# Will this change to a Trainium2 kernel pass its check?

The kernel runs 3 model parts in a row (nomic, lumina, bloom560) on the 8 cores of one Trainium2 chip. It is written with Tile and Bass and kept as a source tree under src/, which a build step joins into one file. The check builds it, runs it in the instruction-level simulator with the race detector on, and compares the outputs with a reference. The source before the change passes.

## The change

~~~diff
--- a/src/common/rope.py
+++ b/src/common/rope.py
@@ -3,27 +3,28 @@
     out = []
     for key, src in (("cos", cos), ("sin", sin)):
         nat = arena.tile(f"{tag}_{key}_nat", [P, tokens // P, 32], BF)
-        out.append(stream.load(nat, [(nat[:], src.rearrange("(t p) e -> p t e", p=P))], queue))
+        out.append(stream.load(nat, [(nat[:], src.rearrange("(p r) e -> p r e", p=P))], queue))
     return out
 def turn_tables(nc, arena, consts, tag, tables, pairs=False):
     out = []
     for key, nat in zip(("cos", "sin"), tables):
-        tiles = nat.shape[1]
-        wide = arena.tile(f"{tag}_{key}_wide", [P, tiles, P], BF)
+        near = nat.shape[1]
+        wide = arena.tile(f"{tag}_{key}_wide", [P, near, P], BF)
         if not pairs:
             dst = wide[:].rearrange("p t (r e) -> p t r e", e=32)
-            nc.scalar.copy(dst, nat[:].unsqueeze(2).to_broadcast([P, tiles, 4, 32]))
+            nc.scalar.copy(dst, nat[:].unsqueeze(2).to_broadcast([P, near, 4, 32]))
         else:
             for h in range(2):
                 dst = wide[:, :, h * 64 : h * 64 + 64].rearrange("p t (e r) -> p t e r", r=2)
-                nc.scalar.copy(dst, nat[:].unsqueeze(3).to_broadcast([P, tiles, 32, 2]))
-        table = arena.tile(f"{tag}_{key}", [P, tiles * P], BF)
-        for t0 in range(0, tiles, 8):
-            n = min(8, tiles - t0)
+                nc.scalar.copy(dst, nat[:].unsqueeze(3).to_broadcast([P, near, 32, 2]))
+        table = arena.tile(f"{tag}_{key}", [P, near * P], BF)
+        home = table[:].rearrange("q (p r) -> q r p", r=near)
+        for r0 in range(0, near, 8):
+            n = min(8, near - r0)
             ps = arena.bank("vec", [P, n, P], BF)
-            for t in range(n):
-                nc.tensor.transpose(ps[:, t, :], wide[:, t0 + t, :], consts.ident)
-            nc.vector.tensor_copy(table[:, t0 * P : (t0 + n) * P], ps[:].rearrange("p t n -> p (t n)"))
+            for r in range(n):
+                nc.tensor.transpose(ps[:, r, :], wide[:, r0 + r, :], consts.ident)
+            nc.vector.tensor_copy(home[:, r0 : r0 + n, :], ps[:])
         out.append(table)
     return out
 def turn(nc, arena, consts_turn, tag, raw, cos, sin, n):
--- a/src/lumina/plan.py
+++ b/src/lumina/plan.py
@@ -9,7 +9,7 @@
     *[Buf(f"l_{k}_wide", TILES * 256, "n.mix", "n.mix") for k in ("cos", "sin")],
     *[Buf(f"l_{k}", TOKENS * 2, "n.mix", "n.mix") for k in ("cos", "sin")],
     Buf("l_cond", CHUNKS * 2, "n.in", "n.att"),
-    Buf("l_wmod", 2 * 3 * MOD_COLS * 256, "n.in", "n.qkv"),
+    Buf("l_wmod", 2 * 3 * MOD_COLS * 256, "n.in", "n.mix"),
     Buf("l_mymod", MOD_COLS * 4, "n.in", "n.mix"),
     Buf("l_modrow", 512, "n.in", "n.mix"),
     Buf("l_modrows", 512, "n.in", "n.ffn"),
--- a/src/nomic/inputs.py
+++ b/src/nomic/inputs.py
@@ -12,12 +12,12 @@
     return tiles
 def load_heads(arena, stream, ins):
     raw = arena.tile("n_wqkv", [P, 3, CHUNKS, 192], BF)
-    parts = [(raw[:, i], ins[f"nomic_w_{k}"].rearrange("(c p) n -> p c n", p=P)) for i, k in enumerate("qkv")]
+    parts = [(raw[:, i], ins[f"nomic_w_{k}"].rearrange("(p c) n -> p c n", p=P)) for i, k in enumerate("qkv")]
     return stream.load(raw, parts, "scalar")
 def turn_x(nc, arena, consts, tiles, xt, t):
     ps = arena.bank("xt", [P, CHUNKS, P], BF)
     for c in range(CHUNKS):
-        nc.tensor.transpose(ps[:, c, :], tiles[t][:, c * P : (c + 1) * P], consts.ident)
+        nc.tensor.transpose(ps[:, c, :], tiles[t][:, c::CHUNKS], consts.ident)
     project.evacuate(nc, t, xt[:, :, t * P : (t + 1) * P], ps[:])
 def select_heads(nc, consts, raw, sel, i):
     own = sel[:, i, :, 0:64]
--- a/src/nomic/mix.py
+++ b/src/nomic/mix.py
@@ -4,7 +4,8 @@
 def project_mix(nc, ps, mix, wo):
     for n0, n in ((0, 512), (512, 256)):
         for r in range(8):
-            nc.tensor.matmul(ps[:, n0 : n0 + n], mix[:, r, :], wo[:, r, n0 : n0 + n], start=r == 0, stop=r == 7)
+            last = nc.tensor.matmul(ps[:, n0 : n0 + n], mix[:, r, :], wo[:, r, n0 : n0 + n], start=r == 0, stop=r == 7)
+    return last
 def first_norm(nc, arena, consts, tag, ps, x, cols, rows):
     n = x.shape[0]
     z = arena.tile(tag + "_z", [n, DIM], F32)
--- a/src/nomic/qkv.py
+++ b/src/nomic/qkv.py
@@ -37,7 +37,7 @@
             out = self.q[1][0:64, at : at + n]
             self.nc.vector.tensor_scalar(out, self.both[64:128, lo : lo + n], mask[64:128, 0:1], None, ALU.mult)
             self.nc.vector.scalar_tensor_tensor(out, self.both[64:128, hi : hi + n], mask[64:128, 1:2], out, ALU.mult, ALU.add)
-    def run(self, tiles, raw, tables, between):
+    def run(self, tiles, raw, tables):
         turn = lambda span: [inputs.turn_x(self.nc, self.arena, self.consts, tiles, self.xt, t) for t in span]
         select = lambda i: inputs.select_heads(self.nc, self.consts, raw, self.sel, i)
         turn(range(4))
@@ -53,7 +53,6 @@
         self.project(1, 2)
         self.rotate(1, 1)
         self.project(0, 0)
-        between()
         self.rotate(1, 2)
         self.project(0, 1)
         self.rotate(0, 0)
--- a/src/schedule.py
+++ b/src/schedule.py
@@ -49,33 +49,34 @@
             tiles = n_inputs.load_x(nc, arena, stream, ins)
             raw = n_inputs.load_heads(arena, stream, ins)
             tables = n_inputs.load_tables(arena, stream, ins)
-            n_cols = n_inputs.load_columns(nc, arena, consts, ins)
-            l_vecs = l_mod.load_vectors(nc, arena, consts, ins)
             own_mod = l_mod.OwnPart(nc, arena, stream, ins)
             own_mod.load()
             wo = n_weights.out_page(stream, ins)
             pages = stream_mod.Pages(n_weights.mlp_pages(stream, ins))
             pages.load(8)
-            own_mod.load()
         with scope("n_qkv"), tc.manual_schedule(engines={ENG.PE, ENG.Activation, ENG.DVE}):
             heads = n_qkv.Heads(nc, arena, consts)
-            heads.run(tiles, raw, tables, lambda: own_mod.multiply(l_vecs, (0, 1)))
+            heads.run(tiles, raw, tables)
         with scope("n_in"):
             own, own_rest = n_inputs.load_own(nc, arena, consts, ins)
             n_rows = n_inputs.load_rows(nc, arena, ins)
+            n_cols = n_inputs.load_columns(nc, arena, consts, ins)
+            l_vecs = l_mod.load_vectors(nc, arena, consts, ins)
         with scope("n_att"):
             recv = n_attend.attend(nc, tc, arena, pipe, consts, heads.q, heads.k, heads.xt, heads.sel)
-        with scope("l_mod"):
-            own_mod.multiply(l_vecs, (2, 3))
-            every = own_mod.share(tc, consts, l_vecs)
         with scope("n_mix"):
             main, rest = recv[:, :, 0 : n_config.MAIN], recv[:, :, n_config.MAIN :]
             ps, ps_rest = arena.bank("acc6", [128, 1024]), arena.bank("r_acc", [n_config.REST, 1024])
             n_mix.project_mix(nc, ps, main, wo)
-            n_mix.project_mix(nc, ps_rest, rest, wo)
+            last = n_mix.project_mix(nc, ps_rest, rest, wo)
             blocks = pages.load()
             x1t, x1 = n_mix.first_norm(nc, arena, consts, "n", ps[:, : n_config.DIM], own[:], n_cols, n_rows)
             xr1t, xr1 = n_mix.first_norm(nc, arena, consts, "nr", ps_rest[:, : n_config.DIM], own_rest[:], n_cols, n_rows)
+        with scope("l_mod"), tc.issue_after(last.ins):
+            own_mod.multiply(l_vecs, (0, 1))
+            own_mod.load()
+            own_mod.multiply(l_vecs, (2, 3))
+            every = own_mod.share(tc, consts, l_vecs)
         with scope("n_ffn"):
             acc = arena.bank("acc6", [128, 1024])
             glu.run(nc, arena, "n", "n_glu", x1t, blocks, len(blocks), [(acc, slice(0, n_config.MAIN), 1)], n_config.DIM)
~~~

## Review

The change moves own_mod's two multiplications and second load behind n_mix, lengthens l_wmod to n.mix, and permutes the rope, head-weight and x layouts. What order do the phases in src/schedule.py have, and what follows n_mix?

~~~text
$ cat -n src/schedule.py | sed -n '1,80p'
1	import concourse.bass as bass
2	from src.banks import BANKS, STAGES
3	from src.bloom560 import attend as b_attend
4	from src.bloom560 import cache as b_cache
5	from src.bloom560 import inputs as b_inputs
6	from src.bloom560 import mlp as b_mlp
7	from src.bloom560 import plan as b_plan
8	from src.common import consts as consts_mod
9	from src.common import glu
10	from src.common import stream as stream_mod
11	from src.common.arena import Arena, Buf
12	from src.common.kinds import ENG
13	from src.common.gather import Gather
14	from src.common.pipe import Pipe
15	from src.lumina import attend as l_attend
16	from src.lumina import config as l_config
17	from src.lumina import fold as l_fold
18	from src.lumina import mix as l_mix
19	from src.lumina import mlp as l_mlp
20	from src.lumina import modulation as l_mod
21	from src.lumina import output as l_output
22	from src.lumina import normed as l_normed
23	from src.lumina import plan as l_plan
24	from src.lumina import qkv as l_qkv
25	from src.lumina import tables as l_tables
26	from src.lumina import weights as l_weights
27	from src.nomic import attend as n_attend
28	from src.nomic import config as n_config
29	from src.nomic import inputs as n_inputs
30	from src.nomic import mix as n_mix
31	from src.nomic import plan as n_plan
32	from src.nomic import qkv as n_qkv
33	from src.nomic import rest as n_rest
34	from src.nomic import weights as n_weights
35	PAGES = [Buf("page", stream_mod.PAGES * stream_mod.PAGE, "n.in", "l.ffn")]
36	def run(tc, ins, outs):
37	    nc = tc.nc
38	    scope = nc.named_scope
39	    with (
40	        tc.tile_pool(name="arena", bufs=1) as sbuf,
41	        tc.tile_pool(name="banks", bufs=1, space=bass.MemoryType.PSUM) as psum,
42	    ):
43	        bufs = consts_mod.BUFS + n_plan.BUFS + l_plan.BUFS + b_plan.BUFS + PAGES
44	        arena = Arena(tc, sbuf, psum, bufs, BANKS, STAGES)
45	        stream = stream_mod.Stream(tc, arena)
46	        consts = consts_mod.Consts(nc, arena)
47	        pipe = Pipe(tc, "att")
48	        with scope("n_in"):
49	            tiles = n_inputs.load_x(nc, arena, stream, ins)
50	            raw = n_inputs.load_heads(arena, stream, ins)
51	            tables = n_inputs.load_tables(arena, stream, ins)
52	            n_cols = n_inputs.load_columns(nc, arena, consts, ins)
53	            l_vecs = l_mod.load_vectors(nc, arena, consts, ins)
54	            own_mod = l_mod.OwnPart(nc, arena, stream, ins)
55	            own_mod.load()
56	            wo = n_weights.out_page(stream, ins)
57	            pages = stream_mod.Pages(n_weights.mlp_pages(stream, ins))
58	            pages.load(8)
59	            own_mod.load()
60	        with scope("n_qkv"), tc.manual_schedule(engines={ENG.PE, ENG.Activation, ENG.DVE}):
61	            heads = n_qkv.Heads(nc, arena, consts)
62	            heads.run(tiles, raw, tables, lambda: own_mod.multiply(l_vecs, (0, 1)))
63	        with scope("n_in"):
64	            own, own_rest = n_inputs.load_own(nc, arena, consts, ins)
65	            n_rows = n_inputs.load_rows(nc, arena, ins)
66	        with scope("n_att"):
67	            recv = n_attend.attend(nc, tc, arena, pipe, consts, heads.q, heads.k, heads.xt, heads.sel)
68	        with scope("l_mod"):
69	            own_mod.multiply(l_vecs, (2, 3))
70	            every = own_mod.share(tc, consts, l_vecs)
71	        with scope("n_mix"):
72	            main, rest = recv[:, :, 0 : n_config.MAIN], recv[:, :, n_config.MAIN :]
73	            ps, ps_rest = arena.bank("acc6", [128, 1024]), arena.bank("r_acc", [n_config.REST, 1024])
74	            n_mix.project_mix(nc, ps, main, wo)
75	            n_mix.project_mix(nc, ps_rest, rest, wo)
76	            blocks = pages.load()
77	            x1t, x1 = n_mix.first_norm(nc, arena, consts, "n", ps[:, : n_config.DIM], own[:], n_cols, n_rows)
78	            xr1t, xr1 = n_mix.first_norm(nc, arena, consts, "nr", ps_rest[:, : n_config.DIM], own_rest[:], n_cols, n_rows)
79	        with scope("n_ffn"):
80	            acc = arena.bank("acc6", [128, 1024])
~~~

Line 20 of src/schedule.py imports src/lumina/modulation.py as l_mod, which holds OwnPart. Which engines and tiles do load, multiply and share use?

~~~text
$ cat -n src/lumina/modulation.py | sed -n '1,80p'
1	from src.common import exchange, vectors
2	from src.common.kinds import ACT, ALU, BF, F32, P
3	from src.lumina.config import CHUNKS, DIM, GATE_A, GATE_M, MOD_COLS, SCALE_A, SCALE_M, SHIFT_A
4	def load_vectors(nc, arena, consts, ins):
5	    gq, gk = ins["lumina_g_qn"], ins["lumina_g_kn"]
6	    return vectors.columns(nc, arena, consts, "l_vec", [
7	        ("cond", ins["lumina_cond"].rearrange("a d -> (a d)")), ("b_mod", ins["lumina_b_mod"]),
8	        ("q", (gq, gq)), ("k", (gk, gk)), ("qk", (gq, gk)),
9	    ])
10	class OwnPart:
11	    def __init__(self, nc, arena, stream, ins):
12	        self.nc, self.arena, self.stream = nc, arena, stream
13	        self.src = ins["lumina_w_mod"].rearrange("(c p) n -> p c n", p=P)
14	        self.parts = []
15	    def load(self):
16	        for _ in range(2):
17	            c0 = 3 * len(self.parts)
18	            w = self.arena.tile("l_wmod", [P, 3, MOD_COLS * P], BF, bufs=2)
19	            self.parts.append(self.stream.load(w, [(w[:], self.src[:, c0 : c0 + 3, :])]))
20	    def multiply(self, vecs, parts):
21	        nc = self.nc
22	        if parts[0] == 0:
23	            self.cond = self.arena.tile("l_cond", [P, CHUNKS], BF)
24	            nc.scalar.activation(self.cond[:], vecs["cond"], ACT.Silu)
25	            self.ps = self.arena.bank("mod", [P, MOD_COLS])
26	        for i in parts:
27	            for m in range(MOD_COLS):
28	                for c in range(3):
29	                    k = 3 * i + c
30	                    nc.tensor.matmul(self.ps[:, m : m + 1], self.parts[i][:, c, m * P : (m + 1) * P], self.cond[:, k : k + 1],
31	                                     start=k == m == 0, stop=k == CHUNKS - 1 and m == MOD_COLS - 1)
32	    def share(self, tc, consts, vecs):
33	        nc, arena = self.nc, self.arena
34	        mine = arena.tile("l_mymod", [P, MOD_COLS], F32)
35	        nc.vector.tensor_tensor(mine[:], self.ps[:], vecs["b_mod"], ALU.add)
36	        turned = arena.bank("mod", [MOD_COLS, P])
37	        nc.tensor.transpose(turned[:], mine[:], consts.ident_f)
38	        row = arena.tile("l_modrow", [MOD_COLS, P], F32)
39	        nc.vector.tensor_copy(row[:], turned[:])
40	        every = nc.dram_tensor("l_mod_all", [8, MOD_COLS, P], F32)
41	        exchange.all_gather(tc, every[:, :, :], row[:], "R c p -> S R c p")
42	        return every.rearrange("r c p -> (r c) p")
43	def columns(nc, arena, consts, every):
44	    rows = arena.tile("l_modrows", [72, P], F32)
45	    nc.gpsimd.dma_start(out=rows[:], in_=every)
46	    ps = arena.bank("vec", [P, 72])
47	    nc.tensor.transpose(ps[:], rows[:], consts.ident_f[:72, :72])
48	    mod = arena.tile("l_mod", [P, 72], F32)
49	    nc.vector.tensor_copy(mod[:], ps[:])
50	    one = arena.tile("l_scale1", [P, 2, CHUNKS], F32)
51	    for i, at in enumerate((SCALE_A, SCALE_M)):
52	        nc.vector.tensor_scalar(one[:, i, :], mod[:, at : at + CHUNKS], 1.0, None, ALU.add)
53	    return mod, one[:, 0, :], one[:, 1, :]
54	def gates(nc, arena, every):
55	    out = []
56	    for key, at in (("a", GATE_A), ("m", GATE_M)):
57	        wide = arena.tile(f"l_gate_{key}", [P, DIM], BF)
58	        vec = every[at : at + CHUNKS, :].rearrange("c p -> (c p)")
59	        nc.gpsimd.dma_start(out=wide[:], in_=vec.partition_broadcast(P))
60	        out.append(wide)
61	    return out
62	def shift_low(nc, arena, mod):
63	    low = arena.tile("l_mod0b", [P, CHUNKS], BF)
64	    nc.vector.tensor_copy(low[:], mod[:, SHIFT_A : SHIFT_A + CHUNKS])
65	    wide = arena.tile("l_mod0w", [P, CHUNKS, P], BF)
66	    nc.scalar.copy(wide[:], low[:].unsqueeze(2).to_broadcast([P, CHUNKS, P]))
67	    return low, wide
~~~

The change lengthens l_wmod in src/lumina/plan.py from n.qkv to n.mix. Which lives do the other buffers of this plan have at n.att and n.mix?

~~~text
$ cat -n src/lumina/plan.py | sed -n '1,70p'
1	from src.common import attention, glu
2	from src.common.arena import Buf
3	from src.common.norm import row_bufs
4	from src.lumina.config import BLOCK, CHUNKS, COLS, DIM, HALF_CHUNKS, HEADS, LAG, MOD_COLS, TILES, TOKENS
5	BUFS = [
6	    Buf("l_vec_rows", 256, "n.in", "n.in"),
7	    Buf("l_vec", 24 * 4, "n.in", "l.qkv"),
8	    *[Buf(f"l_{k}_nat", TILES * 32 * 2, "n.mix", "n.mix") for k in ("cos", "sin")],
9	    *[Buf(f"l_{k}_wide", TILES * 256, "n.mix", "n.mix") for k in ("cos", "sin")],
10	    *[Buf(f"l_{k}", TOKENS * 2, "n.mix", "n.mix") for k in ("cos", "sin")],
11	    Buf("l_cond", CHUNKS * 2, "n.in", "n.att"),
12	    Buf("l_wmod", 2 * 3 * MOD_COLS * 256, "n.in", "n.qkv"),
13	    Buf("l_mymod", MOD_COLS * 4, "n.in", "n.mix"),
14	    Buf("l_modrow", 512, "n.in", "n.mix"),
15	    Buf("l_modrows", 512, "n.in", "n.ffn"),
16	    Buf("l_mod", 72 * 4, "n.in", "l.ffn"),
17	    *[Buf(f"l_gate_{k}", DIM * 2, "n.ffn", "l.out") for k in "am"],
18	    Buf("l_scale1", 2 * CHUNKS * 4, "n.in", "l.ffn"),
19	    Buf("l_mod0b", CHUNKS * 2, "n.mix", "n.ln2"),
20	    Buf("l_mod0w", CHUNKS * 256, "n.mix", "n.ln2"),
21	    *[Buf(f"l_w{h}", HALF_CHUNKS * 3 * COLS * 2, "n.mix", "n.ln2") for h in range(2)],
22	    Buf("l_wf", HALF_CHUNKS * 3 * COLS * 2, "n.ffn", "l.att"),
23	    Buf("l_fold", 2 * 3 * COLS * 4, "n.mix", "n.ln2"),
24	    Buf("l_bqk", 3 * 4, "n.ffn", "l.qkv"),
25	    Buf("l_bv", COLS * 2, "n.ffn", "l.att"),
26	    Buf("l_hat", HALF_CHUNKS * BLOCK * 2, "l.in", "l.in"),
27	    Buf("l_xn", HALF_CHUNKS * BLOCK * 2, "l.in", "l.qkv"),
28	    Buf("l_xall", 8 * HALF_CHUNKS * BLOCK * 2, "l.in", "l.att"),
29	    *[Buf(f"l_{k}{i}", 512 * 2, "l.qkv", "l.qkv") for k in ("raw", "sq", "ta", "tb", "nrm") for i in range(2)],
30	    *[Buf(f"l_rms{i}", 512 * 4, "l.qkv", "l.qkv") for i in range(2)],
31	    *[Buf(f"l_{k}_{g}", TOKENS * 2, "n.mix", "l.qkv") for k in ("cos", "sin") for g in ("q", "k", "qk")],
32	    Buf("l_gains", 4 * 2, "n.mix", "n.mix"),
33	    Buf("l_swapped", 4 * 4, "n.mix", "n.mix"),
34	    Buf("l_eps", 4, "n.in", "l.qkv"),
35	    *[Buf(f"l_{k}{h}", TOKENS * 2, "l.qkv", "l.att") for k in "qk" for h in range(HEADS)],
36	    Buf("l_v", TILES * HEADS * 256, "l.att", "l.att"),
37	    *attention.bufs(Buf, "l", TOKENS, TOKENS, "l.att", "l.att"),
38	    *[Buf(f"l_send{i}", 8 * BLOCK * 2, "l.att", "l.mix") for i in range(3)],
39	    *[Buf(f"l_recv{i}", 8 * BLOCK * 2, "l.att", "l.mix") for i in range(2)],
40	    Buf("l_pair", 4 * BLOCK * 2, "l.mix", "l.mix"),
41	    Buf("l_x2", DIM * 4, "l.mix", "l.out"),
42	    Buf("l_hat2", DIM * 2, "l.mix", "l.mix"),
43	    Buf("l_h2", CHUNKS * BLOCK * 2, "l.mix", "l.ffn"),
44	    Buf("l_h2both", 2 * CHUNKS * BLOCK * 2, "l.mix", "l.ffn"),
45	    Buf("l_part", DIM * 2, "l.ffn", "l.out"),
46	    Buf("l_parts", DIM * 2, "l.ffn", "l.out"),
47	    Buf("l_y", DIM * 2, "l.ffn", "b.in"),
48	    Buf("l_first", 8 * 16 * 2, "l.out", "b.in"),
49	    *glu.bufs(Buf, "l", 2 * BLOCK, LAG, "l.ffn", "l.ffn"),
50	    *row_bufs(Buf, "l_ln", "l.in", "l.mix"),
51	]
~~~

Those lines show l_cond ending at n.att in src/lumina/plan.py line 11, while the change would write and read it behind n_mix. The hazards are the shared bytes of l_cond, the moved n_cols and the mod bank. How does src/common/arena.py place buffers and banks, and what does it check?

~~~text
$ cat -n src/common/arena.py | sed -n '1,49p'
1	from typing import NamedTuple
2	from src.common.kinds import BANK, F32
3	class Buf(NamedTuple):
4	    name: str
5	    nbytes: int
6	    first: str
7	    last: str
8	class Banks(NamedTuple):
9	    first: int
10	    size: int
11	    slots: int
12	ORDERS = (
13	    lambda size, life: (-size,),
14	    lambda size, life: (-size * life,),
15	    lambda size, life: (-life, -size),
16	    lambda size, life: (-(size > 4096), -life, -size),
17	)
18	def layout(bufs, stages, limit):
19	    when = {s: i for i, s in enumerate(stages)}
20	    spans = [(b.name, -(-b.nbytes // 64) * 64, when[b.first], when[b.last]) for b in bufs]
21	    assert len({s[0] for s in spans}) == len(spans) and all(lo <= hi for _, _, lo, hi in spans)
22	    best, least = None, limit + 1
23	    for order in ORDERS:
24	        placed, top = [], 0
25	        for name, size, lo, hi in sorted(spans, key=lambda s: (order(s[1], s[3] - s[2] + 1), s)):
26	            spot = 0
27	            for start, end in sorted((s, s + n) for _, s, n, l, h in placed if l <= hi and h >= lo):
28	                if start - spot >= size:
29	                    break
30	                spot = max(spot, end)
31	            placed.append((name, spot, size, lo, hi))
32	            top = max(top, spot + size)
33	        if top < least:
34	            best, least = {name: spot for name, spot, *_ in placed}, top
35	    assert best is not None, f"the plan does not fit in {limit} bytes"
36	    return best
37	class Arena:
38	    def __init__(self, tc, sbuf, psum, bufs, banks, stages):
39	        self.tc, self.nc, self._sbuf, self._psum = tc, tc.nc, sbuf, psum
40	        self.at = layout(bufs, stages, tc.nc.sbuf_bytes_remaining - 1024)
41	        self.size = {b.name: b.nbytes for b in bufs}
42	        self.banks = banks
43	    def tile(self, name, shape, dtype, bufs=1):
44	        return self._sbuf.tile(list(shape), dtype, name=name, tag=name, bufs=bufs, offset=self.at[name])
45	    def bank(self, name, shape, dtype=F32):
46	        first, size, slots = self.banks[name]
47	        full = [*shape]
48	        return self._psum.tile(full, dtype, name=name, tag=f"{name}_{size}", bufs=slots, offset=first * BANK,
49	                               padded_shape=None)
~~~

src/common/arena.py lines 18 to 36 place buffers by size and stated life, and tile passes an explicit offset; an ended life may be shared with a later one. Which stages exist in src/banks.py, and which bank do mod, acc6, r_acc, xt and vec use?

~~~text
$ cat -n src/banks.py | sed -n '1,14p'
1	from src.common.arena import Banks
2	STAGES = ["n.in", "n.qkv", "n.att", "n.mix", "n.ffn", "n.ln2", "l.in", "n.rest", "l.qkv", "l.att", "l.mix", "l.ffn",
3	          "l.out", "b.in", "b.att", "b.mix", "b.ffn"]
4	BANKS = {
5	    "xt": Banks(0, 1, 2), "qk": Banks(2, 1, 2), "turn": Banks(4, 1, 2),
6	    "vec": Banks(7, 1, 1), "mod": Banks(6, 1, 1),
7	    **{f"{key}{i}": Banks(at + i, 1, 1) for key, at in (("ms", 0), ("qk", 2), ("turn", 4)) for i in range(2)},
8	    "score0": Banks(0, 2, 1), "score1": Banks(2, 2, 1), "st0": Banks(4, 1, 1), "st1": Banks(5, 1, 1),
9	    "mix0": Banks(6, 1, 1), "mix1": Banks(7, 1, 1),
10	    "acc6": Banks(0, 2, 1), "r_acc": Banks(2, 2, 1), "r_gate": Banks(4, 1, 1), "r_up": Banks(5, 1, 1), "turned": Banks(7, 1, 1),
11	    "n_glu": Banks(5, 1, 2), "acc": Banks(0, 3, 1), "acc_other": Banks(3, 3, 1), "glu": Banks(6, 1, 2),
12	    "kt": Banks(3, 1, 2), "bq": Banks(0, 1, 1), "bv": Banks(1, 1, 1), "bs": Banks(2, 1, 1), "bn": Banks(3, 1, 1),
13	    "bt": Banks(4, 1, 1), "bm": Banks(5, 1, 1), "stat": Banks(6, 1, 2),
14	}
~~~

src/banks.py places mod on bank 6, where mix0, glu, stat and one n_glu slot lie too, and vec, turned and mix1 on bank 7. Which lines of src/ take a bank from the arena?

~~~text
$ grep -rnE '\.bank\(' src
src/bloom560/inputs.py:39:        ps = arena.bank("vec", [P, 1])
src/bloom560/mlp.py:7:    ps = arena.bank("bq", [P, CHUNKS, TOKENS])
src/bloom560/mlp.py:19:    ps = arena.bank("bs", [P, HID_TILES, TOKENS])
src/bloom560/mlp.py:27:    ps = arena.bank("bq", [P, CHUNKS, TOKENS])
src/bloom560/mlp.py:39:    nat = arena.bank("bt", [TOKENS, CHUNKS, P], BF)
src/bloom560/cache.py:19:            ps = self.arena.bank("kt", [P, PARTS, P], BF)
src/bloom560/attend.py:11:    ps = arena.bank("bq", [P, 2, TOKENS])
src/bloom560/attend.py:14:    pv = arena.bank("bv", [TOKENS, P])
src/bloom560/attend.py:34:    past, new = arena.bank("bs", [P, PAST]), arena.bank("bn", [P, 1])
src/bloom560/attend.py:46:    pt = arena.bank("bt", [P, PARTS, P], BF)
src/bloom560/attend.py:56:    pnt = arena.bank("bn", [TOKENS, P], BF)
src/bloom560/attend.py:59:    mix = arena.bank("bm", [P, HEADS, 64])
src/bloom560/attend.py:68:    turned = arena.bank("bv", [P, TOKENS])
src/schedule.py:73:            ps, ps_rest = arena.bank("acc6", [128, 1024]), arena.bank("r_acc", [n_config.REST, 1024])
src/schedule.py:80:            acc = arena.bank("acc6", [128, 1024])
src/common/transpose.py:6:        ps = arena.bank(bank, [P, 6, n], BF)
src/common/norm.py:33:    total = arena.bank("stat", [P, n])
src/common/norm.py:42:    var = arena.bank("stat", [P, n])
src/common/rope.py:23:            ps = arena.bank("vec", [P, n, P], BF)
src/common/rope.py:30:    ps = arena.bank("turn", [P, n])
src/common/vectors.py:15:    ps = arena.bank("vec", [P, total], BF)
src/common/attention.py:19:        self.score = [arena.bank(f"score{i}", [P, 1024]) for i in range(2)]
src/common/attention.py:20:        self.st = [arena.bank(f"st{i}", [P, 512]) for i in range(2)]
src/common/attention.py:21:        self.mix = [arena.bank(f"mix{i}", [P, 512]) for i in range(2)]
src/common/glu.py:9:    ps = arena.bank(bank, [P, 2, n])
src/nomic/inputs.py:18:    ps = arena.bank("xt", [P, CHUNKS, P], BF)
src/nomic/rest.py:8:        a, b = arena.bank("r_gate", [P, 8, REST]), arena.bank("r_up", [P, 8, REST])
src/nomic/rest.py:21:    turned = arena.bank("r_gate", [P, CHUNKS, REST])
src/nomic/rest.py:28:    ps = arena.bank("r_acc", [REST, 1024])
src/nomic/qkv.py:21:        ps = self.arena.bank("qk", [P, w])
src/lumina/mix.py:9:    acc = arena.bank("acc", [P, DIM])
src/lumina/output.py:3:    ps = arena.bank("turned", [P, 8, 16], BF)
src/lumina/tables.py:12:    ps = arena.bank("vec", [P, 4])
src/lumina/mlp.py:11:    own, other = arena.bank("acc", [P, DIM]), arena.bank("acc_other", [P, DIM])
src/lumina/fold.py:19:    ps = arena.bank("vec", [P, 3])
src/lumina/fold.py:27:    ps = arena.bank("vec", [P, COLS])
src/lumina/qkv.py:17:        self.ps, self.ms, self.turn = ([arena.bank(f"{key}{i}", [P, 512]) for i in range(2)] for key in ("qk", "ms", "turn"))
src/lumina/modulation.py:25:            self.ps = self.arena.bank("mod", [P, MOD_COLS])
src/lumina/modulation.py:36:        turned = arena.bank("mod", [MOD_COLS, P])
src/lumina/modulation.py:46:    ps = arena.bank("vec", [P, 72])
~~~

src/common/attention.py lines 19 to 21 take mix0 and mix1. Does the attention of nomic use mix0, on the bank that mod occupies, and on which engines?

~~~text
$ cat -n src/nomic/attend.py | sed -n '1,54p'
1	from src.common import exchange, project
2	from src.common.attention import Attention, Block, halves
3	from src.common.kinds import ALU, BF, P
4	from src.nomic.config import BLOCK, CHUNKS, KEY_CHUNK, MAIN, QUERY_BLOCKS, REST, SCALE, SHARED_BLOCKS, TILES, TOKENS
5	def _own_store(send, q0, w):
6	    n = REST if q0 < 256 else MAIN
7	    if q0 < 256:
8	        out = send[:, q0 // REST : (q0 + w) // REST, MAIN:BLOCK]
9	    else:
10	        out = send[:, (q0 - 256) // MAIN : (q0 - 256 + w) // MAIN, 0:MAIN]
11	    cut = lambda x: x.rearrange("p (s n) -> p s n", n=n)
12	    return lambda vector, mix, inv: vector.tensor_tensor(out, cut(mix), cut(inv), ALU.mult)
13	def _shared_store(send, q0, mask):
14	    n, cols = (REST, slice(MAIN, BLOCK)) if q0 == 0 else (MAIN, slice(0, MAIN))
15	    good, _ = halves(False)
16	    cut = lambda x: x.rearrange("p (s n) -> p s n", n=n)
17	    def store(vector, mix, inv):
18	        for half in range(2):
19	            out, keep = send[good, 4 * half : 4 * half + 4, cols], mask[good, half : half + 1]
20	            last = vector.scalar_tensor_tensor(out, cut(mix), keep, cut(inv), ALU.mult, ALU.mult)
21	        return last
22	    return store
23	def _values(xt, sel, v, t0):
24	    n = min(4, TILES - t0)
25	    def fill(att, i):
26	        nc, pipe, ps = att.nc, att.pipe, att.mix[i % 2]
27	        pipe.wait("tensor", att.free.get(("mix", i % 2)))
28	        view = ps[:, : n * P].rearrange("p (t e) -> p t e", e=P)
29	        for t in range(n):
30	            tok = slice((t0 + t) * P, (t0 + t + 1) * P)
31	            last = project.accumulate(nc, view[:, t, :], ((xt[:, c, tok], sel[:, 2, c, :]) for c in range(CHUNKS)))
32	        pipe.wait("scalar", pipe.mark("tensor", last))
33	        nc.scalar.copy(v[:, t0 : t0 + n, 0, 0:64], view[:, :, 0:64])
34	        done = pipe.mark("scalar", nc.scalar.copy(v[:, t0 : t0 + n, 1, 64:128], view[:, :, 64:128]))
35	        att.free["mix", i % 2] = done
36	        return done
37	    return fill
38	def attend(nc, tc, arena, pipe, consts, q, k, xt, sel):
39	    send = [arena.tile("n_send0", [64, 8, BLOCK], BF), arena.tile("n_send1", [P, 8, BLOCK], BF)]
40	    v = arena.tile("n_v", [P, TILES, 2, 128], BF)
41	    nc.gpsimd.memset(v[:, :, 0, 64:128], 1.0)
42	    nc.gpsimd.memset(v[:, :, 1, 0:64], 1.0)
43	    att = Attention(arena, pipe, consts, "n", TOKENS, KEY_CHUNK, SCALE)
44	    own = [Block(q[0], k[0], lambda t: v[:, t, 0, :], q0, w, True, _own_store(send[0], q0, w), send[0]) for q0, w in QUERY_BLOCKS]
45	    both = [Block(q[1], k[1], lambda t: v[:, t, 1, :], q0, w, False, _shared_store(send[1], q0, consts.mask), send[1]) for q0, w in SHARED_BLOCKS]
46	    pipe.begin()
47	    with tc.tile_critical(name="n_att", done=pipe.done):
48	        att.run(own + both, [_values(xt, sel, v, t0) for t0 in range(0, TILES, 4)])
49	        pipe.close(att.tiles() + [(v, ("tensor", "scalar")), (xt, ("tensor",)), (sel, ("tensor",)),
50	                                  (consts.mask, ("vector",)), *[(x, ("tensor", "scalar")) for x in q], *[(x, ("tensor",)) for x in k]],
51	                   att.stored.values())
52	    recv = arena.tile("n_recv", [P, 8, BLOCK], BF)
53	    exchange.all_to_all(tc, [(recv[0:64], send[0][:]), (recv[64:128], send[1][64:128])], "R p S n -> S p R n")
54	    return recv
~~~

src/nomic/attend.py line 26 uses mix, so banks 6 and 7 go to mix0 and mix1. A further hazard opens: load_columns and load_vectors now trace after n_qkv, with the vec bank beside mix1. Which tiles and engines do those loads use in src/common/vectors.py?

~~~text
$ cat -n src/common/vectors.py | sed -n '1,24p'
1	from src.common.kinds import BF, F32, P
2	def columns(nc, arena, consts, name, vectors):
3	    spans, total = {}, 0
4	    for key, vec in vectors:
5	        rows = 1 if isinstance(vec, tuple) else vec.shape[0] // P
6	        spans[key] = (total, rows, vec)
7	        total += rows
8	    rows_t = arena.tile(name + "_rows", [total, P], BF)
9	    for start, rows, vec in spans.values():
10	        if isinstance(vec, tuple):
11	            for h, part in enumerate(vec):
12	                nc.gpsimd.dma_start(out=rows_t[start : start + 1, 64 * h : 64 * h + 64], in_=part.rearrange("(a e) -> a e", a=1))
13	        else:
14	            nc.gpsimd.dma_start(out=rows_t[start : start + rows, :], in_=vec.rearrange("(c p) -> c p", p=P))
15	    ps = arena.bank("vec", [P, total], BF)
16	    nc.tensor.transpose(ps[:], rows_t[:], consts.ident[:total, :total])
17	    cols = arena.tile(name, [P, total], F32)
18	    nc.vector.tensor_copy(cols[:], ps[:])
19	    return {key: cols[:, start : start + rows] for key, (start, rows, _) in spans.items()}
20	def repeated(nc, arena, name, vec, dtype=BF):
21	    n = vec.shape[0]
22	    out = arena.tile(name, [P, n], dtype)
23	    nc.gpsimd.dma_start(out=out[:], in_=vec.rearrange("(a n) -> a n", a=1).squeeze(0).partition_broadcast(P))
24	    return out
~~~

The rows tiles of the vectors carry their own plan lines. Which buffers of src/nomic/plan.py have lives at n.in, n.qkv and n.att, and how large are they?

~~~text
$ cat -n src/nomic/plan.py | sed -n '1,44p'
1	from src.common import attention, glu
2	from src.common.arena import Buf
3	from src.common.norm import row_bufs
4	from src.nomic.config import BLOCK, CHUNKS, DIM, HID_TILES, KEY_CHUNK, MAIN, REST, TILES, TOKENS
5	BUFS = [
6	    *[Buf(f"n_x{t}", 2 * DIM * 2, "n.in", "n.qkv") for t in range(0, TILES, 2)],
7	    Buf("n_xt", CHUNKS * TOKENS * 2, "n.in", "n.att"),
8	    Buf("n_own", DIM * 2, "n.att", "n.mix"),
9	    Buf("n_own_r", DIM * 2, "n.att", "n.rest"),
10	    Buf("n_vec_rows", 256, "n.in", "n.in"),
11	    Buf("n_vec", 12 * 4, "n.in", "n.rest"),
12	    *[Buf(f"n_row_{k}", DIM * 2, "n.att", "n.rest") for k in ("g_a", "b_a", "g_m", "b_m")],
13	    *[Buf(f"n_{k}_nat", TILES * 32 * 2, "n.in", "n.qkv") for k in ("cos", "sin")],
14	    *[Buf(f"n_{k}_wide", TILES * 256, "n.in", "n.qkv") for k in ("cos", "sin")],
15	    *[Buf(f"n_{k}", TOKENS * 2, "n.in", "n.qkv") for k in ("cos", "sin")],
16	    Buf("n_wqkv", 3 * CHUNKS * 192 * 2, "n.in", "n.qkv"),
17	    Buf("n_wsel", 3 * CHUNKS * 128 * 2, "n.in", "n.att"),
18	    *[Buf(f"n_{k}", 2 * 512 * 2, "n.qkv", "n.qkv") for k in ("raw", "ta", "tb")],
19	    Buf("n_qall", TOKENS * 2, "n.qkv", "n.qkv"),
20	    Buf("n_q0", TOKENS * 2, "n.qkv", "n.att"),
21	    Buf("n_q1", TOKENS, "n.qkv", "n.att"),
22	    Buf("n_k0", TOKENS * 2, "n.qkv", "n.att"),
23	    Buf("n_k1", TOKENS * 2, "n.qkv", "n.att"),
24	    Buf("n_v", TILES * 2 * 128 * 2, "n.att", "n.att"),
25	    *attention.bufs(Buf, "n", TOKENS, KEY_CHUNK, "n.att", "n.att"),
26	    *[Buf(f"n_send{i}", 8 * BLOCK * 2, "n.att", "n.mix") for i in range(2)],
27	    Buf("n_recv", 8 * BLOCK * 2, "n.att", "n.rest"),
28	    Buf("n_z", DIM * 4, "n.mix", "n.ln2"),
29	    Buf("n_hat", DIM * 2, "n.mix", "n.ln2"),
30	    Buf("n_x1t", CHUNKS * 256, "n.mix", "n.ffn"),
31	    Buf("n_x1", DIM * 4, "n.mix", "n.ln2"),
32	    Buf("n_y", DIM * 2, "n.ln2", "l.mix"),
33	    *glu.bufs(Buf, "n", MAIN, 1, "n.ffn", "n.ffn"),
34	    *row_bufs(Buf, "n_ln", "n.mix", "n.ln2"),
35	    Buf("nr_z", DIM * 4, "n.mix", "n.rest"),
36	    Buf("nr_hat", DIM * 2, "n.mix", "n.rest"),
37	    Buf("nr_x1t", CHUNKS * REST * 2, "n.mix", "n.rest"),
38	    Buf("nr_x1", DIM * 4, "n.mix", "n.rest"),
39	    Buf("nr_act", 2 * 8 * REST * 2, "n.rest", "n.rest"),
40	    Buf("nr_hid", HID_TILES * REST * 2, "n.rest", "n.rest"),
41	    Buf("nr_down", CHUNKS * REST * 4, "n.rest", "n.rest"),
42	    Buf("nr_y", DIM * 2, "n.rest", "l.qkv"),
43	    *row_bufs(Buf, "nr_ln", "n.mix", "n.rest"),
44	]
~~~

The layout permutations need the other side of nomic's inputs. How are x, the head weights, own rows and the columns laid out in src/nomic/inputs.py?

~~~text
$ cat -n src/nomic/inputs.py | sed -n '1,38p'
1	import concourse.bass as bass
2	from src.common import project, rope, vectors
3	from src.common.kinds import ALU, BF, P
4	from src.nomic.config import CHUNKS, DIM, MAIN, REST, SKIP, TILES, TOKENS
5	def load_x(nc, arena, stream, ins):
6	    src = ins["nomic_x"].rearrange("(t p) d -> p t d", p=P)
7	    tiles = []
8	    for t in range(0, TILES, 2):
9	        pair = arena.tile(f"n_x{t}", [P, 2, DIM], BF)
10	        stream.load(pair, [(pair[:], src[:, t : t + 2, :])])
11	        tiles += [pair[:, 0, :], pair[:, 1, :]]
12	    return tiles
13	def load_heads(arena, stream, ins):
14	    raw = arena.tile("n_wqkv", [P, 3, CHUNKS, 192], BF)
15	    parts = [(raw[:, i], ins[f"nomic_w_{k}"].rearrange("(c p) n -> p c n", p=P)) for i, k in enumerate("qkv")]
16	    return stream.load(raw, parts, "scalar")
17	def turn_x(nc, arena, consts, tiles, xt, t):
18	    ps = arena.bank("xt", [P, CHUNKS, P], BF)
19	    for c in range(CHUNKS):
20	        nc.tensor.transpose(ps[:, c, :], tiles[t][:, c * P : (c + 1) * P], consts.ident)
21	    project.evacuate(nc, t, xt[:, :, t * P : (t + 1) * P], ps[:])
22	def select_heads(nc, consts, raw, sel, i):
23	    own = sel[:, i, :, 0:64]
24	    nc.vector.tensor_scalar(own, raw[:, i, :, 0:64], consts.mask[:, 0:1], None, ALU.mult)
25	    nc.vector.scalar_tensor_tensor(own, raw[:, i, :, 64:128], consts.mask[:, 1:2], own, ALU.mult, ALU.add)
26	    nc.scalar.copy(sel[:, i, :, 64:128], raw[:, i, :, 128:192])
27	def load_own(nc, arena, consts, ins):
28	    x, pid = ins["nomic_x"], consts.pid
29	    main, rest = arena.tile("n_own", [P, DIM], BF), arena.tile("n_own_r", [REST, DIM], BF)
30	    nc.gpsimd.dma_start(out=main[:], in_=x[bass.ds(pid * MAIN + SKIP, MAIN), :])
31	    nc.gpsimd.dma_start(out=rest[:], in_=x[bass.ds(pid * REST, REST), :])
32	    return main, rest
33	def load_tables(arena, stream, ins):
34	    return rope.load_tables(arena, stream, "n", ins["nomic_cos"], ins["nomic_sin"], TOKENS, "scalar")
35	def load_columns(nc, arena, consts, ins):
36	    return vectors.columns(nc, arena, consts, "n_vec", [(k, ins["nomic_" + k]) for k in ("g_a", "b_a")])
37	def load_rows(nc, arena, ins):
38	    return {k: vectors.repeated(nc, arena, "n_row_" + k, ins["nomic_" + k]) for k in ("g_a", "b_a", "g_m", "b_m")}
~~~

src/nomic/inputs.py lines 15 and 20 both turn to the same index of d, so those two layouts agree if a stepped slice is taken. Open are the rows tiles, l_cond and the mod bank. The build of the queries and keys matters for engine order. Which PE, Activation and DVE order does heads.run pin, and which bank and tile does each step take in src/nomic/qkv.py?

~~~text
$ cat -n src/nomic/qkv.py | sed -n '1,64p'
1	from src.common import project, rope
2	from src.common.kinds import ALU, BF, P
3	from src.nomic import inputs
4	from src.nomic.config import CHUNKS, HALF, TILES, TOKENS
5	SPANS = ((0, 512), (512, 512), (1024, 256))
6	class Heads:
7	    def __init__(self, nc, arena, consts):
8	        self.nc, self.arena, self.consts = nc, arena, consts
9	        self.xt = arena.tile("n_xt", [P, CHUNKS, TOKENS], BF)
10	        self.sel = arena.tile("n_wsel", [P, 3, CHUNKS, 128], BF)
11	        self.k = [arena.tile(f"n_k{i}", [P, TOKENS], BF) for i in range(2)]
12	        self.q = [arena.tile("n_q0", [P, TOKENS], BF), arena.tile("n_q1", [P, HALF], BF)]
13	        self.both = arena.tile("n_qall", [P, TOKENS], BF)
14	        for tile in self.q + self.k:
15	            nc.gpsimd.memset(tile[64:128, :], 0.0)
16	        for tile in self.k:
17	            nc.gpsimd.memset(tile[64:65, :], 1.0)
18	        self.raw = {}
19	    def project(self, which, n):
20	        nc, (n0, w) = self.nc, SPANS[n]
21	        ps = self.arena.bank("qk", [P, w])
22	        project.accumulate(nc, ps[:], ((self.sel[:, which, c, :], self.xt[:, c, n0 : n0 + w]) for c in range(CHUNKS)))
23	        self.raw[which, n] = self.arena.tile("n_raw", [P, 512], BF, bufs=2)
24	        nc.scalar.copy(self.raw[which, n][:, :w], ps[:])
25	    def rotate(self, which, n):
26	        nc, (n0, w) = self.nc, SPANS[n]
27	        span = slice(n0, n0 + w)
28	        raw = self.raw[which, n][:, :w]
29	        a, b = rope.turn(nc, self.arena, self.consts.turn_half, "n", raw, self.cos[:, span], self.sin[:, span], w)
30	        homes = [x[0:64, span] for x in self.k] if which else [self.q[0][0:64, span], self.both[64:128, span]]
31	        for h, home in enumerate(homes):
32	            rows = slice(64 * h, 64 * h + 64)
33	            nc.vector.tensor_tensor(home, a[rows], b[rows], ALU.add)
34	    def shared_half(self):
35	        mask = self.consts.mask
36	        for at, lo, hi, n in ((0, 0, 128, 128), (128, 256, 768, 512)):
37	            out = self.q[1][0:64, at : at + n]
38	            self.nc.vector.tensor_scalar(out, self.both[64:128, lo : lo + n], mask[64:128, 0:1], None, ALU.mult)
39	            self.nc.vector.scalar_tensor_tensor(out, self.both[64:128, hi : hi + n], mask[64:128, 1:2], out, ALU.mult, ALU.add)
40	    def run(self, tiles, raw, tables, between):
41	        turn = lambda span: [inputs.turn_x(self.nc, self.arena, self.consts, tiles, self.xt, t) for t in span]
42	        select = lambda i: inputs.select_heads(self.nc, self.consts, raw, self.sel, i)
43	        turn(range(4))
44	        self.cos, self.sin = rope.turn_tables(self.nc, self.arena, self.consts, "n", tables)
45	        turn(range(4, 6))
46	        select(1)
47	        self.project(1, 0)
48	        turn(range(6, 8))
49	        self.project(1, 1)
50	        self.rotate(1, 0)
51	        turn(range(8, TILES))
52	        select(0)
53	        self.project(1, 2)
54	        self.rotate(1, 1)
55	        self.project(0, 0)
56	        between()
57	        self.rotate(1, 2)
58	        self.project(0, 1)
59	        self.rotate(0, 0)
60	        self.project(0, 2)
61	        self.rotate(0, 1)
62	        self.rotate(0, 2)
63	        self.shared_half()
64	        select(2)
~~~

Line 60 of src/schedule.py names PE, Activation and DVE for the order of heads.run, and the change drops from heads.run the call between() and its parameter. The weightiest open hazard: the two rows tiles have life n.in alone, yet now trace behind n_qkv and could sit on q or k bytes. What does an allocation on bytes of an unreleased tile wait for: what do the docs say about tile release and explicit offsets?

~~~text
$ grep -rnE '(offset=).{0,140}|(release|reuse).{0,80}(trace|program) order|deadlock.{0,100}(tile|slot|release)|sbuf_bytes_remaining|(SBUF|partition).{0,60}reserv' docs
(library or docs, not printed)
~~~

The docs matches point to 02-tile.md line 48: overlapping offset tiles are allowed, and the first write of one waits for users of those written earlier. The full layout was not shown. Does the build order the rows tiles, n_k0 and the vec and mix1 banks, or find a cycle?

## Verdict

1. The change permutes three layouts, moves load_columns and load_vectors behind heads.run, and moves the modulation behind n_mix.
2. Layouts: inputs.py pairs chunk c, partition p with row p*CHUNKS+c on both sides, and home undoes the rope permutation. This hazard is closed.
3. Rows: src/nomic/plan.py line 10 and src/lumina/plan.py line 6 keep both rows tiles for n.in alone. n_k0 lives n.qkv to n.att (line 22), so arena.py line 27 lets them share bytes. Under the size-first order the rows likely fall on n_k0; the chosen order was not established. Before, the rows were traced ahead of n_k0. Now qkv.py lines 14 to 15 write n_k0 first, so the rows wait for its attention readers.
4. vectors.py lines 15 to 16 then transpose rows into vec, bank 7, which is mix1's bank (banks.py lines 6 and 9). It is traced before attention, so mix1 waits for vec, vec for rows, and rows for attention: a cycle.
5. l_cond ends at n.att (src/lumina/plan.py line 11) but is now written behind n_mix; it may wait on an n_mix tile. This stays open, also towards deadlock.

Forecast: deadlock.

## The check

~~~text
tile_stack_nomic_lumina_bloom560.py: 44 modules, 1726 lines
E   concourse.bass_interp.DeadlockException: Deadlock detected!
E   Tile page_1107 (needed by I-6765, InstRemoteWaitInc from src/common/stream.py:14) is waiting for a slot of tag 'page' (without tag= or offset=, a tile's tag is its name) of pool 'arena' (bufs=9); all of that tag's slots are held by page_167, page_175, page_181, page_187, page_192, page_198, page_204, page_209, page_215.
E   Tile l_wmod_1230 (needed by I-6770, InstRemoteWaitInc from src/common/stream.py:14) is waiting for a slot of tag 'l_wmod' (without tag= or offset=, a tile's tag is its name) of pool 'arena' (bufs=2); all of that tag's slots are held by l_wmod_157, l_wmod_162.
E   Tile l_sin_nat_1768 (needed by I-6785, InstRemoteWaitInc from src/common/stream.py:14) is waiting for a slot of tag 'l_sin_nat' (without tag= or offset=, a tile's tag is its name) of pool 'arena' (bufs=1); live tiles on the bytes of that tag's free slots: n_k0_226.
E   Tile l_cos_nat_1763 (needed by I-6780, InstRemoteWaitInc from src/common/stream.py:14) is waiting for a slot of tag 'l_cos_nat' (without tag= or offset=, a tile's tag is its name) of pool 'arena' (bufs=1); live tiles on the bytes of that tag's free slots: n_xt_224.
E   Tile l_gains_1801 (needed by I-1805, InstMemset from src/lumina/tables.py:11) is waiting for a slot of tag 'l_gains' (without tag= or offset=, a tile's tag is its name) of pool 'arena' (bufs=1); live tiles on the bytes of that tag's free slots: n_xt_224.
E   Tile n_vec_rows_480 (needed by I-481, InstDMACopy from src/common/vectors.py:14) is waiting for a slot of tag 'n_vec_rows' (without tag= or offset=, a tile's tag is its name) of pool 'arena' (bufs=1); live tiles on the bytes of that tag's free slots: n_k0_226.
E   Tile l_vec_rows_487 (needed by I-488, InstDMACopy from src/common/vectors.py:14) is waiting for a slot of tag 'l_vec_rows' (without tag= or offset=, a tile's tag is its name) of pool 'arena' (bufs=1); live tiles on the bytes of that tag's free slots: n_k0_226.
E   Tile l_inv0_3336 (needed by I-6892, InstRemoteWaitInc from src/lumina/attend.py:37) is waiting for a slot of tag 'l_inv0' (without tag= or offset=, a tile's tag is its name) of pool 'arena' (bufs=1); live tiles on the bytes of that tag's free slots: n_send1_502.
E   Tile l_inv1_3337 (needed by I-6893, InstRemoteWaitInc from src/lumina/attend.py:37) is waiting for a slot of tag 'l_inv1' (without tag= or offset=, a tile's tag is its name) of pool 'arena' (bufs=1); live tiles on the bytes of that tag's free slots: n_own_468, n_send1_502.
E   Tile l_w0_1836 (needed by I-6790, InstRemoteWaitInc from src/common/stream.py:14) is waiting for a slot of tag 'l_w0' (without tag= or offset=, a tile's tag is its name) of pool 'arena' (bufs=1); live tiles on the bytes of that tag's free slots: n_wsel_225, n_xt_224.
E   Tile l_k1_2472 (needed by I-2478, InstMemset from src/lumina/qkv.py:9) is waiting for a slot of tag 'l_k1' (without tag= or offset=, a tile's tag is its name) of pool 'arena' (bufs=1); live tiles on the bytes of that tag's free slots: n_own_r_469, n_recv_1065.
E   Tile b_slope_5893 (needed by I-5894, InstDMACopy from src/bloom560/inputs.py:38) is waiting for a slot of tag 'b_slope' (without tag= or offset=, a tile's tag is its name) of pool 'arena' (bufs=1); live tiles on the bytes of that tag's free slots: n_v_503.
E   Tile l_w1_1843 (needed by I-6795, InstRemoteWaitInc from src/common/stream.py:14) is waiting for a slot of tag 'l_w1' (without tag= or offset=, a tile's tag is its name) of pool 'arena' (bufs=1); live tiles on the bytes of that tag's free slots: n_prob0_512, n_wsel_225.
E   Tile l_q0_2468 (needed by I-2474, InstMemset from src/lumina/qkv.py:9) is waiting for a slot of tag 'l_q0' (without tag= or offset=, a tile's tag is its name) of pool 'arena' (bufs=1); live tiles on the bytes of that tag's free slots: n_row_b_m_478, n_row_g_a_472.
E   Tile l_q1_2469 (needed by I-2475, InstMemset from src/lumina/qkv.py:9) is waiting for a slot of tag 'l_q1' (without tag= or offset=, a tile's tag is its name) of pool 'arena' (bufs=1); live tiles on the bytes of that tag's free slots: n_row_g_a_472, n_row_g_m_476.
E   Tile l_k2_2473 (needed by I-2479, InstMemset from src/lumina/qkv.py:9) is waiting for a slot of tag 'l_k2' (without tag= or offset=, a tile's tag is its name) of pool 'arena' (bufs=1); live tiles on the bytes of that tag's free slots: n_own_r_469, n_row_b_a_474, n_row_b_m_478.
E   If the tiles on a line above must be live at the same time, raise bufs= for their tag or give some of them another tag.
E   If tiles on the same bytes must be live at the same time, give one of them other bytes, for example with offset= or a larger ring window.
Core 0 deadlocked waiting for tile slot page_1107 (space=SB, bytes=1572864, tag=Some("page_arena_95")) in I-6765
Core 0 deadlocked waiting for tile slot l_wmod_1230 (space=SB, bytes=884736, tag=Some("l_wmod_arena_95")) in I-6770
Core 0 deadlocked waiting for tile slot l_sin_nat_1768 (space=SB, bytes=65536, tag=Some("l_sin_nat_arena_95")) in I-6785
Core 0 deadlocked waiting for tile slot l_cos_nat_1763 (space=SB, bytes=65536, tag=Some("l_cos_nat_arena_95")) in I-6780
Core 0 deadlocked waiting for tile slot l_gains_1801 (space=SB, bytes=4096, tag=Some("l_gains_arena_95")) in I-1805
Core 0 deadlocked waiting for tile slot n_vec_rows_480 (space=SB, bytes=32768, tag=Some("n_vec_rows_arena_95")) in I-481
Core 0 deadlocked waiting for tile slot n_vec_rows_480 (space=SB, bytes=32768, tag=Some("n_vec_rows_arena_95")) in I-482
Core 0 deadlocked waiting for tile slot l_vec_rows_487 (space=SB, bytes=32768, tag=Some("l_vec_rows_arena_95")) in I-488
Core 0 deadlocked waiting for tile slot l_vec_rows_487 (space=SB, bytes=32768, tag=Some("l_vec_rows_arena_95")) in I-489
Core 0 deadlocked waiting for tile slot l_vec_rows_487 (space=SB, bytes=32768, tag=Some("l_vec_rows_arena_95")) in I-490
Core 0 deadlocked waiting for tile slot l_vec_rows_487 (space=SB, bytes=32768, tag=Some("l_vec_rows_arena_95")) in I-491
Core 0 deadlocked waiting for tile slot l_vec_rows_487 (space=SB, bytes=32768, tag=Some("l_vec_rows_arena_95")) in I-492
Core 0 deadlocked waiting for tile slot l_vec_rows_487 (space=SB, bytes=32768, tag=Some("l_vec_rows_arena_95")) in I-493
Core 0 deadlocked waiting for tile slot l_vec_rows_487 (space=SB, bytes=32768, tag=Some("l_vec_rows_arena_95")) in I-494
Core 0 deadlocked waiting for tile slot l_vec_rows_487 (space=SB, bytes=32768, tag=Some("l_vec_rows_arena_95")) in I-495
Core 0 deadlocked waiting for tile slot l_inv0_3336 (space=SB, bytes=262144, tag=Some("l_inv0_arena_95")) in I-6892
Core 0 deadlocked waiting for tile slot l_inv1_3337 (space=SB, bytes=262144, tag=Some("l_inv1_arena_95")) in I-6893
Core 0 deadlocked waiting for tile slot l_w0_1836 (space=SB, bytes=884736, tag=Some("l_w0_arena_95")) in I-6790
Core 0 deadlocked waiting for tile slot l_k1_2472 (space=SB, bytes=262144, tag=Some("l_k1_arena_95")) in I-2478
~~~

## Finding the cause

The run answered: both rows tiles wait for n_k0's bytes, as reasoned, and the build finds the cycle. The list does not name l_cond, whose plan life nevertheless ends one stage before its new use. Does the build get through with the three lives matched to their uses?

The message names n_vec_rows_480 and l_vec_rows_487, both waiting for the bytes of live tile n_k0_226. Their plan lives, src/nomic/plan.py line 10 and src/lumina/plan.py line 6, end at n.in, so layout puts them on n_k0. The change moves load_columns and load_vectors behind heads.run, so n_k0 is written first and the rows wait for attention, its last reader. The transposes of src/common/vectors.py line 16 fill vec on bank 7, which mix1 of attention takes later, so attention waits for the rows. The other listed slots, such as n_xt and n_wsel, are held behind that stalled attention. In src/lumina/plan.py line 11, l_cond ends at n.att although the change writes it behind n_mix; the message does not name it.

~~~diff
--- a/src/lumina/plan.py
+++ b/src/lumina/plan.py
@@ -3,12 +3,12 @@
 from src.common.norm import row_bufs
 from src.lumina.config import BLOCK, CHUNKS, COLS, DIM, HALF_CHUNKS, HEADS, LAG, MOD_COLS, TILES, TOKENS
 BUFS = [
-    Buf("l_vec_rows", 256, "n.in", "n.in"),
+    Buf("l_vec_rows", 256, "n.in", "n.att"),
     Buf("l_vec", 24 * 4, "n.in", "l.qkv"),
     *[Buf(f"l_{k}_nat", TILES * 32 * 2, "n.mix", "n.mix") for k in ("cos", "sin")],
     *[Buf(f"l_{k}_wide", TILES * 256, "n.mix", "n.mix") for k in ("cos", "sin")],
     *[Buf(f"l_{k}", TOKENS * 2, "n.mix", "n.mix") for k in ("cos", "sin")],
-    Buf("l_cond", CHUNKS * 2, "n.in", "n.att"),
+    Buf("l_cond", CHUNKS * 2, "n.in", "n.mix"),
     Buf("l_wmod", 2 * 3 * MOD_COLS * 256, "n.in", "n.mix"),
     Buf("l_mymod", MOD_COLS * 4, "n.in", "n.mix"),
     Buf("l_modrow", 512, "n.in", "n.mix"),
--- a/src/nomic/plan.py
+++ b/src/nomic/plan.py
@@ -7,7 +7,7 @@
     Buf("n_xt", CHUNKS * TOKENS * 2, "n.in", "n.att"),
     Buf("n_own", DIM * 2, "n.att", "n.mix"),
     Buf("n_own_r", DIM * 2, "n.att", "n.rest"),
-    Buf("n_vec_rows", 256, "n.in", "n.in"),
+    Buf("n_vec_rows", 256, "n.in", "n.att"),
     Buf("n_vec", 12 * 4, "n.in", "n.rest"),
     *[Buf(f"n_row_{k}", DIM * 2, "n.att", "n.rest") for k in ("g_a", "b_a", "g_m", "b_m")],
     *[Buf(f"n_{k}_nat", TILES * 32 * 2, "n.in", "n.qkv") for k in ("cos", "sin")],
~~~

The build likely orders the kernel, since the rows no longer share bytes with any tile of n.qkv or n.att and l_cond with none of n.mix. The outputs then likely agree with the reference. The risk left is another slot wait, or a semaphore race on the stream.

~~~text
tile_stack_nomic_lumina_bloom560.py: 44 modules, 1726 lines
Relative error of output 0 in the simulator: 3.898e-03
Relative error of output 1 in the simulator: 4.540e-03
Relative error of output 2 in the simulator: 5.905e-03
1 passed
~~~

The fix was run again with one part left out at a time (lines of the changed kernel):
- src/lumina/plan.py:6: needed; without it: E   concourse.bass_interp.DeadlockException: Deadlock detected!
- src/lumina/plan.py:11: not needed, the check passes without it.
- src/nomic/plan.py:10: needed; without it: E   concourse.bass_interp.DeadlockException: Deadlock detected!

What is left of the fix, which passes:

~~~diff
--- a/src/lumina/plan.py
+++ b/src/lumina/plan.py
@@ -3,7 +3,7 @@
 from src.common.norm import row_bufs
 from src.lumina.config import BLOCK, CHUNKS, COLS, DIM, HALF_CHUNKS, HEADS, LAG, MOD_COLS, TILES, TOKENS
 BUFS = [
-    Buf("l_vec_rows", 256, "n.in", "n.in"),
+    Buf("l_vec_rows", 256, "n.in", "n.att"),
     Buf("l_vec", 24 * 4, "n.in", "l.qkv"),
     *[Buf(f"l_{k}_nat", TILES * 32 * 2, "n.mix", "n.mix") for k in ("cos", "sin")],
     *[Buf(f"l_{k}_wide", TILES * 256, "n.mix", "n.mix") for k in ("cos", "sin")],
--- a/src/nomic/plan.py
+++ b/src/nomic/plan.py
@@ -7,7 +7,7 @@
     Buf("n_xt", CHUNKS * TOKENS * 2, "n.in", "n.att"),
     Buf("n_own", DIM * 2, "n.att", "n.mix"),
     Buf("n_own_r", DIM * 2, "n.att", "n.rest"),
-    Buf("n_vec_rows", 256, "n.in", "n.in"),
+    Buf("n_vec_rows", 256, "n.in", "n.att"),
     Buf("n_vec", 12 * 4, "n.in", "n.rest"),
     *[Buf(f"n_row_{k}", DIM * 2, "n.att", "n.rest") for k in ("g_a", "b_a", "g_m", "b_m")],
     *[Buf(f"n_{k}_nat", TILES * 32 * 2, "n.in", "n.qkv") for k in ("cos", "sin")],
~~~

## Why

The change traces load_columns and load_vectors in src/schedule.py behind heads.run, while the plans keep n_vec_rows and l_vec_rows for stage n.in alone. The build stopped in a deadlock of Tile's scheduler that names both tiles as waiting on the bytes of n_k0, which attention reads. The other half of the cycle, vec and mix1 sharing bank 7 in src/banks.py, is read from the source; the runs do not isolate it. With both lives ended at n.att the check passed, and leaving out either line brought a deadlock back, while the line for l_cond was not needed.

In these runs, rows tiles with life n.in held when traced ahead of n_k0; traced behind it, the build deadlocked while either kept that life and passed with both lives to n.att.

Read before the verdict: src/schedule.py:1-80, src/lumina/modulation.py:1-80, src/lumina/plan.py:1-70, src/common/arena.py:1-49, src/banks.py:1-14, src/nomic/attend.py:1-54, src/common/vectors.py:1-24, src/nomic/plan.py:1-44, src/nomic/inputs.py:1-38, src/nomic/qkv.py:1-64.
